# Will this change to a Trainium2 kernel pass its check?

The kernel runs 3 model parts in a row (bertb, ebf, cerebras) on the 8 cores of one Trainium2 chip. It is written with Tile and Bass and kept as a source tree under src/, which a build step joins into one file. The check builds it, runs it in the instruction-level simulator with the race detector on, and compares the outputs with a reference. The source before the change passes.

## The change

~~~diff
--- a/src/bertb/load.py
+++ b/src/bertb/load.py
@@ -10,8 +10,13 @@
 def projections(p):
     for name in ("k", "q", "v"):
         w, src = p.new("bertb.w" + name), p.ins["bertb_w_" + name][:, :].rearrange("(c k) n -> k c n", k=PARTS)
-        p.sp.dma_start(out=w[:, :, 0:64], in_=src[:, :, bass.ds(p.pid * 64, 64)])
-        p.sp.dma_start(out=w[:, :, 64:128], in_=src[:, :, bass.ds(p.pair * 64 + 512, 64)])
+        p.queue.dma_start(out=w[:, :, 0:64], in_=src[:, :, bass.ds(p.pid * 64, 64)])
+        p.queue.dma_start(out=w[:, :, 64:128], in_=src[:, :, bass.ds(p.pair * 64 + 512, 64)])
+def output_projection(p):
+    wo, src = p.new("bertb.wo"), p.ins["bertb_w_o"]
+    p.sp.dma_start(out=wo[0:64, :, :], in_=src[0:512, :].rearrange("(r d) n -> d r n", d=64))
+    for odd in range(2):
+        p.sp.dma_start(out=wo[64:128, odd::2, :], in_=src[512:768, :].rearrange("(r d) n -> d r n", d=64))
 def residuals(p):
     for part, lo in ((MAIN, SPLIT), (HEAD, 0)):
         p.sp.dma_start(out=p.new("bertb.x_" + part.name)[:], in_=p.ins["bertb_x"][bass.ds(p.pid * part.rows + lo, part.rows), :])
--- a/src/bertb/mix.py
+++ b/src/bertb/mix.py
@@ -5,12 +5,12 @@
     return exchange.Round(p, [p.new("bertb.mixT_" + part.name)[:] for part in (MAIN, HEAD)]).open()
 def send(p, r, part):
     r.all_to_all(p.get("bertb.stage_" + part.name)[:], "R p (S t) -> S p R t", t=part.rows)
-def project(p, bank, stream, part, wide):
+def project(p, bank, part, wide):
     name, n, mixT = part.name, part.rows, p.get("bertb.mixT_" + part.name)
     ps = wide.next([1024], parts=n)
     terms = [(p.get("ident")[:n, :n], p.get("bertb.x_" + name)[:]), bank.term(p, "b_o", n)]
-    wo = [stream.take(f"bertb.wo{i}") for i in range(2)]
-    rows(p, ps, terms + [(mixT[:, r, :], wo[r // 4][:, r % 4, :]) for r in range(8)], D)
+    wo = p.get("bertb.wo")
+    rows(p, ps, terms + [(mixT[:, r, :], wo[:, r, :]) for r in range(8)], D)
     return ps
 def normal(p, part, ps):
     norm.normal_rows(p, p.new("bertb.z_" + part.name), ps, part.rows)
--- a/src/bertb/plan.py
+++ b/src/bertb/plan.py
@@ -25,17 +25,9 @@
     for name in ("b_o", "b_down", "g_m", "b_m"):
         bank.add(name, "bertb_" + name, 0, D)
     return bank
-def wo_source(half):
-    def source(p):
-        src, r0 = p.ins["bertb_w_o"], 4 * half
-        out = [((slice(0, 64), slice(None), slice(None)), src[r0 * 64 : (r0 + 4) * 64, :].rearrange("(r d) n -> d r n", d=64))]
-        shared = src[512 + r0 * 32 : 512 + r0 * 32 + 128, :].rearrange("(r d) n -> d r n", d=64)
-        return out + [((slice(64, 128), slice(odd, 4, 2), slice(None)), shared) for odd in range(2)]
-    return source
 def loads():
-    out = [Load(f"bertb.wo{i}", [4, D], wo_source(i)) for i in range(2)]
-    out += [Load("bertb.up", [KC * FF], packed_source("bertb_w_up", 4), slots=4)]
-    return out + [Load(f"bertb.down{i}", [KC, D], rows_source("bertb_w_down", i * KC, KC)) for i in range(4)]
+    up = Load("bertb.up", [KC * FF], packed_source("bertb_w_up", 4), slots=4)
+    return [up] + [Load(f"bertb.down{i}", [KC, D], rows_source("bertb_w_down", i * KC, KC)) for i in range(4)]
 def bufs():
     b = []
     def add(key, free, first, last, dtype=BF16, **kw):
@@ -46,6 +38,7 @@
         add(name, [KC, 128], "b.load", "b.qkv")
     for name in ("qT", "kA", "kB"):
         add(name, [TOKENS], "b.load", "b.attn")
+    add("wo", [8, D], "b.load", "b.mix")
     add("qB", [TOKENS // 2], "b.qkv", "b.attn")
     add("v", [QT, 128], "b.qkv", "b.attn")
     add("p", [TOKENS], "b.attn", "b.attn", slots=3)
--- a/src/cerebras/attention.py
+++ b/src/cerebras/attention.py
@@ -5,17 +5,24 @@
 def emit(p, cols, ring):
     qT, kT, v, stage = (p.get("cerebras.qT"), p.get("cerebras.kT"), p.get("cerebras.v"), p.new("cerebras.stage"))
     causal, shared = p.get("cerebras.causal"), p.get("cerebras.causal_b")
-    units = [(qT[:, 0, t * PARTS : (t + 1) * PARTS], 0, causal[:, t, :], [(4 * t, None)]) for t in range(QT)]
-    units.append((p.get("cerebras.qB")[:], 1, shared[:], [(0, constants.EVEN), (4, constants.ODD)]))
-    for q, head, mask, places in units:
-        s, probs, pT, scratch, mix = (ring.next([TOKENS]), p.new("cerebras.p"), p.new("cerebras.pT"), p.new("cerebras.s"), p.new("cerebras.mix"))
-        p.pe.matmul(s[:], lhsT=q, rhs=kT[:, head, :], start=True, stop=True)
-        total = exp_rows_biased(p, probs[:], s[:], mask, scratch[:], PARTS, scratch[:])
-        transpose_probs(p, ring, probs, pT[:], PARTS, PARTS, range(QT), "dve")
-        o = ring.next([PARTS])
+    units = [(p.get("cerebras.qB")[:], 1, shared[:], [(0, constants.EVEN), (4, constants.ODD)])]
+    units += [(qT[:, 0, t * PARTS : (t + 1) * PARTS], 0, causal[:, t, :], [(4 * t, None)]) for t in range(QT)]
+    probs, totals, scores = ([], [], [])
+    for q, head, mask, _ in units:
+        scores.append(ring.next([TOKENS]))
+        p.pe.matmul(scores[-1][:], lhsT=q, rhs=kT[:, head, :], start=True, stop=True)
+    for (q, head, mask, _), s in zip(units, scores):
+        probs.append(p.new("cerebras.p"))
+        totals.append(exp_rows_biased(p, probs[-1][:], s[:], mask, PARTS))
+    outs = []
+    for (q, head, mask, _), x in zip(units, probs):
+        pT, o = p.new("cerebras.pT"), ring.next([PARTS])
+        transpose_probs(p, ring, x, pT[:], PARTS, PARTS, range(QT), "dve")
         weighted_rows(p, o[:], lambda i: pT[:, i, :], lambda i: v[:, i, head * 128 : (head + 1) * 128], QT)
+        outs.append(o)
+    for (q, head, mask, places), o, total in zip(units, outs, totals):
+        mix, oT = p.new("cerebras.mix"), ring.next([PARTS], BF16)
         p.dve.tensor_scalar(out=mix[:], in0=o[:], scalar1=inverse(p, total, PARTS), scalar2=None, op0=ALU.mult)
-        oT = ring.next([PARTS], BF16)
         p.pe.transpose(oT[:], mix[:], p.get("ident")[:])
         for at, keep in places:
             put(p, stage[:, at : at + 4, head, :], oT[:].rearrange("p (s t) -> p s t", t=OWN), cols.col(p, f"v{head}"), keep)
--- a/src/cerebras/plan.py
+++ b/src/cerebras/plan.py
@@ -65,7 +65,6 @@
         add(name, [2, TOKENS], "qkv", "attn")
     add("qB", [PARTS], "qkv", "attn")
     add("v", [QT, 256], "qkv", "attn")
-    add("s", [TOKENS], "attn", "attn", F32, slots=3)
     add("p", [TOKENS], "attn", "attn", slots=3)
     add("pT", [QT, PARTS], "attn", "attn", slots=3)
     add("mix", [PARTS], "attn", "attn", slots=3)
--- a/src/common/constants.py
+++ b/src/common/constants.py
@@ -28,7 +28,7 @@
     p.pool.memset(p.new("neg_half")[:], -0.5)
 def load_masks(p):
     table = p.nc.inline_tensor(mask_table(), name="core_masks")
-    p.sp.dma_start(out=p.new("masks")[:], in_=table[bass.ds(p.pid, 1), :, :].rearrange("a p c -> (a p) c"))
+    p.queue.dma_start(out=p.new("masks")[:], in_=table[bass.ds(p.pid, 1), :, :].rearrange("a p c -> (a p) c"))
 def mask(p, column, lo=0, hi=PARTS, n=1):
     return p.get("masks")[lo:hi, column : column + n]
 
--- a/src/common/program.py
+++ b/src/common/program.py
@@ -6,9 +6,9 @@
         self.flip = 0
     def stage(self, name):
         self.arena.now = name
-    def read_index(self):
-        self.pid = self.sp.partition_id()
-        self.pair = self.nc.s_assert_within(self.pid >> 1, 0, 3)
+    def read_index(self, engine):
+        pid = engine.partition_id()
+        self.pid, self.pair, self.queue = pid, self.nc.s_assert_within(pid >> 1, 0, 3), engine
     def evac_engine(self):
         self.flip ^= 1
         return "dve" if self.flip else "act"
--- a/src/common/softmax.py
+++ b/src/common/softmax.py
@@ -1,9 +1,9 @@
 from src.common.types import ALU, AF, BF16, F32, PARTS
-def exp_rows_biased(p, probs, scores, bias, scratch, rows, flat):
+def exp_rows_biased(p, probs, scores, bias, rows):
     top = p.small.tile([PARTS, 1], F32, name="top")
-    p.dve.tensor_tensor_reduce(out=scratch, in0=scores, in1=bias, op0=ALU.add, op1=ALU.min, scale=-1.0, scalar=1e30, accum_out=top[:rows, :])
+    p.dve.tensor_tensor_reduce(out=scores, in0=scores, in1=bias, op0=ALU.add, op1=ALU.min, scale=-1.0, scalar=1e30, accum_out=top[:rows, :])
     total = p.small.tile([PARTS, 1], F32, name="total")
-    p.act.activation(probs, flat, AF.Exp, bias=top[:rows, :], scale=-1.0, accum_out=total[:rows, :])
+    p.act.activation(probs, scores, AF.Exp, bias=top[:rows, :], scale=-1.0, accum_out=total[:rows, :])
     return total[:rows, :]
 def inverse(p, total, rows):
     inv = p.small.tile([PARTS, 1], F32, name="inv")
--- /dev/null
+++ b/src/common/warm.py
@@ -0,0 +1,5 @@
+def warm(p, n, bank):
+    ps, moving = p.arena.banks(bank, [512], name="warm"), p.get("ident")[:].unsqueeze(1).to_broadcast([128, 4, 128])
+    for _ in range(n):
+        p.pe.matmul(ps[:].rearrange("p (a b) -> p a b", a=4), lhsT=p.get("ident")[:], rhs=moving, start=True, stop=True)
+
--- a/src/ebf/attention.py
+++ b/src/ebf/attention.py
@@ -22,10 +22,10 @@
     c, pos = h // 2, stream.take(f"ebf.pos{h // 6}")
     q, k_all = p.get("ebf.qO" if h % 2 else "ebf.qE"), p.get("ebf.k_all")[:].rearrange("p r (c t) -> p r c t", t=OWN)
     halves = lambda x: x.rearrange("p (i t) -> p i t", i=2)
-    s, probs, scratch = ring.next([2, 512], parts=COLS), p.new("ebf.p"), p.new("ebf.s")
+    s, probs = ring.next([2, 512], parts=COLS), p.new("ebf.p")
     for i in range(2):
         p.pe.matmul(s[:, i, :HALF], lhsT=q[:, c, :], rhs=k_all[:, 4 * i : 4 * i + 4, c, :], start=True, stop=True)
-    total = exp_rows_biased(p, probs[:], s[:, :, :HALF], halves(pos[:, h % 6, :]), halves(scratch[:]), COLS, scratch[:])
+    total = exp_rows_biased(p, halves(probs[:]), s[:, :, :HALF], halves(pos[:, h % 6, :]), COLS)
     if h % 6 == 5:
         stream.done(f"ebf.pos{h // 6}")
     return probs, total
--- a/src/ebf/plan.py
+++ b/src/ebf/plan.py
@@ -22,8 +22,8 @@
 def loads():
     out = [Load("ebf." + key, [KC * D], packed_source("ebf_w_" + key[1])) for key in ("wk", "wv", "wq")]
     out += [Load(f"ebf.in{2 - i}", [KC, FF], packed_cols_source("ebf_w_in", (1 - i) * FF, FF), slots=2) for i in range(2)]
-    out += [Load(f"ebf.out{i}", [KC, D], rows_source("ebf_w_out", i * KC, KC)) for i in range(2)]
-    out += [Load(f"ebf.pos{i}", [HEADS // 2, TOKENS], position_source(i), parts=COLS) for i in range(2)]
+    pos = [Load(f"ebf.pos{i}", [HEADS // 2, TOKENS], position_source(i), parts=COLS) for i in range(2)]
+    out += pos[:1] + [Load(f"ebf.out{i}", [KC, D], rows_source("ebf_w_out", i * KC, KC)) for i in range(2)] + pos[1:]
     half = lambda i: Load(f"ebf.merge{i}", [KC, D], rows_source("ebf_w_merge", i * KC, KC))
     out += [half(1), Load("ebf.wo", [KC * D], packed_source("ebf_w_o")), half(0)]
     out += [Load("ebf.mup", [KC * FF], packed_source("ebf_w_mup", 2), slots=2)]
@@ -41,7 +41,7 @@
         return out + [(rows(HALO + OWN, COLS), view(0, HALO)[:, :, bass.ds(before, TOKENS)])]
     return source
 def taps():
-    cols = Columns("taps", "b.load", "b.qkv", "e.attn")
+    cols = Columns("taps", "b.load", "b.mix", "b.ffn")
     cols.add("taps", TAPS * FC, matrix("ebf_taps"))
     cols.add("merge_taps", MERGE_TAPS * FC, matrix("ebf_merge_taps"))
     return cols
@@ -49,19 +49,19 @@
     b = []
     def add(key, free, first, last, dtype=BF16, **kw):
         b.append(Buf("ebf." + key, free, dtype, first, last, **kw))
-    add("diag", [TAPS * FC, 128], "b.attn", "e.attn")
-    add("merge_diag", [MERGE_TAPS * FC, 128], "b.attn", "e.merge")
+    add("diag", [TAPS * FC, 128], "b.ffn", "e.attn")
+    add("merge_diag", [MERGE_TAPS * FC, 128], "b.ffn", "e.merge")
     add("z", [D], "e.front", "e.front", parts=OWN)
     add("ends", [2, KC, HALO], "e.front", "e.front")
-    add("edges", [8, 2 * KC * HALO], "b.ffn", "e.kv")
+    add("edges", [8, 2 * KC * HALO], "e.front", "e.kv")
     add("pick", [2, KC * HALO, 8], "e.kv", "e.kv", F32)
     add("halo", [2, KC * HALO], "e.kv", "e.kv", F32)
     add("hA", [KC, COLS], "e.front", "e.kv")
     add("hG", [KC, COLS], "e.front", "e.gate")
     add("k_own", [KC, OWN], "e.kv", "e.kv")
     add("v_own", [D], "e.kv", "e.kv", parts=OWN)
-    add("k_all", [8, KC * OWN], "b.ffn", "e.attn")
-    add("v_all", [8, D], "b.ffn", "e.attn", parts=OWN)
+    add("k_all", [8, KC * OWN], "e.front", "e.attn")
+    add("v_all", [8, D], "e.front", "e.attn", parts=OWN)
     add("qE", [KC, COLS], "b.attn", "e.attn")
     add("qO", [KC, COLS], "b.attn", "e.attn")
     add("gate", [FC, COLS], "e.gate", "e.attn")
@@ -70,7 +70,6 @@
     add("gated", [FC, NEAR], "e.attn", "e.attn")
     add("pair", [FC, NEAR], "e.attn", "e.merge")
     add("merged", [FC, OWN], "e.attn", "e.merge")
-    add("s", [TOKENS], "e.attn", "e.attn", F32, parts=COLS, slots=2)
     add("p", [TOKENS], "e.attn", "e.attn", parts=COLS, slots=2)
     add("pT", [8, COLS], "e.attn", "e.attn", parts=OWN, slots=2)
     add("mix", [D], "e.attn", "e.merge", parts=COLS)
--- a/src/schedule.py
+++ b/src/schedule.py
@@ -23,6 +23,8 @@
 from src.common.program import Program
 from src.common.stream import Stream
 from src.common.types import BF16
+from src.common.warm import warm
+from src.common.weave import Filler
 from src.common.weave import run as run_all
 from src.common.weave import weave
 from src.ebf import attention as ebf_attention
@@ -68,27 +70,28 @@
             cerebras(p, stream, cols[2], banks[2], narrow, spreads[1])
 def load(p, stream, cols, banks, taps):
     bertb_load.inputs(p)
-    p.read_index()
+    p.read_index(p.act)
     bertb_load.projections(p)
+    cols[0].load(p, p.act)
+    constants.load_masks(p)
     constants.emit(p)
     bertb_qkv.clear(p)
+    warm(p, 8, 5)
+    bertb_load.output_projection(p)
+    stream.start()
+    p.read_index(p.sp)
     taps.load(p, p.pool)
-    cols[0].load(p, p.sp)
-    constants.load_masks(p)
-    stream.start()
-    bertb_load.residuals(p)
     for b in banks:
         b.emit(p, p.pool)
     cols[1].load(p, p.pool)
     cols[2].load(p, p.sp)
+    bertb_load.residuals(p)
 def bertb(p, stream, cols, bank, taps, narrow, wide):
     p.stage("b.qkv")
     bertb_qkv.emit(p, cols[0], narrow)
-    taps.turn(p, 7)
     p.stage("b.attn")
     r, lanes = bertb_mix.open_round(p), Lanes(p, "bertb")
     ebf_front.clear_queries(p)
-    ebf_front.diagonals(p, taps, "ebf.diag", "taps", TAPS * FC, FC)
     for part in PARTS_HERE:
         p.new("bertb.mix_" + part.name)
         p.new("bertb.stage_" + part.name)
@@ -96,34 +99,37 @@
     bertb_mix.send(p, r, MAIN)
     bertb_mix.send(p, r, HEAD)
     r.close()
-    ebf_front.diagonals(p, taps, "ebf.merge_diag", "merge_taps", MERGE_TAPS * FC, FC)
     p.stage("b.mix")
     bertb_qkv.spread_norm_rows(p, bank, narrow)
-    cols[1].turn(p, 3)
-    cols[2].turn(p, 3)
-    bertb_mix.normal(p, MAIN, bertb_mix.project(p, bank, stream, MAIN, wide))
-    rows = bertb_mix.project(p, bank, stream, HEAD, wide)
-    stream.done("bertb.wo0", "bertb.wo1")
+    for c in (taps, cols[1], cols[2]):
+        c.turn(p, 3)
+    bertb_mix.normal(p, MAIN, bertb_mix.project(p, bank, MAIN, wide))
+    rows = bertb_mix.project(p, bank, HEAD, wide)
     bertb_mix.turn(p, cols[0], MAIN, narrow)
     bertb_mix.normal(p, HEAD, rows)
     p.stage("b.ffn")
+    ebf_front.diagonals(p, taps, "ebf.diag", "taps", TAPS * FC, FC)
     run_all(bertb_ffn.up(p, cols[0], stream, MAIN, narrow))
     bertb_mix.turn(p, cols[0], HEAD, narrow)
+    run_all(bertb_ffn.up(p, cols[0], stream, HEAD, narrow))
+    stream.done("bertb.up")
+    stream.hold()
     run_all(bertb_ffn.down_main(p, bank, stream, wide))
+    ebf_front.diagonals(p, taps, "ebf.merge_diag", "merge_taps", MERGE_TAPS * FC, FC)
 def ebf(p, stream, all_cols, banks, narrow, wide, spread):
     cols, bank = all_cols[1], banks[1]
+    p.stage("e.front")
     y0 = [bertb_out.tensor(p, part) for part in PARTS_HERE]
     r = ebf_kv.open_round(p, bertb_out.places(*y0))
     spread.emit(p, p.nc.inline_tensor(cerebras_tables.average(64), name="average64"))
-    p.stage("e.front")
     ebf_front.normal(p)
-    run_all(bertb_ffn.up(p, all_cols[0], stream, HEAD, narrow))
-    stream.done("bertb.up")
-    stream.hold()
-    ebf_front.own(p, r, cols, narrow)
+    head = Filler(bertb_ffn.down_head(p, banks[0], stream, BankRing(p.arena, [2, 3], "h"), spread))
+    head.some(22)
+    few = BankRing(p.arena, [0, 1], "k")
+    ebf_front.own(p, r, cols, few)
     p.stage("e.kv")
-    arrived = ebf_kv.emit(p, r, cols, bank, stream, wide, narrow)
-    run_all(bertb_ffn.down_head(p, banks[0], stream, narrow, spread))
+    arrived = ebf_kv.emit(p, r, cols, bank, stream, wide, few)
+    head.rest()
     stream.done(*(f"bertb.down{i}" for i in range(4)))
     ebf_front.halo(p, cols)
     ebf_gate.queries(p, cols, stream, narrow)
@@ -140,7 +146,6 @@
     cerebras_tables.consts(p)
     ebf_merge.finish(p, cols, stream, BankRing(p.arena, [2, 3, 4, 5], "m"))
     bertb_out.store(p, *y0)
-    stream.hold()
     p.stage("e.mlp")
     ebf_mlp.emit(p, cols, bank, stream, wide, narrow)
 def cerebras(p, stream, cols, bank, narrow, spread):
@@ -148,17 +153,20 @@
     y1_rows = ebf_out.rows(p)
     r = cerebras_front.open_round(p, y1_rows)
     spread.emit(p, p.nc.inline_tensor(cerebras_tables.average(32), name="average32"))
-    stream.resume(cerebras_front.emit(p, r, narrow))
+    cerebras_front.emit(p, r, narrow)
+    warm(p, 20, 7)
     cerebras_front.spread(p, cols)
     p.stage("c.qkv")
+    cerebras_qkv.emit(p, cols, stream, narrow)
     ebf_out.send(p, r)
-    cerebras_qkv.emit(p, cols, stream, narrow)
     cerebras_front.residual(p, y1_rows)
     p.stage("c.attn")
     cerebras_attention.emit(p, cols, narrow)
     cerebras_mix.send(p, r)
+    warm(p, 16, 7)
     p.stage("c.mix")
     cerebras_mix.emit(p, r, cols, bank, stream, narrow, spread)
+    warm(p, 16, 7)
     p.stage("c.ffn")
     ebf_out.store(p, y1_rows)
     cerebras_ffn.emit(p, r, cols, stream, BankRing(p.arena, [0, 1], "f"))
~~~

## Review

The diff reorders src/schedule.py, adds a Filler around down_head, moves or drops stream calls, and adds warm on fixed banks 5 and 7. How are the rings narrow and wide, the arena and the stream set up in src/schedule.py, and in what order do the stages stand around the hunks?

~~~text
$ cat -n src/schedule.py | sed -n '36,115p'
36	from src.ebf.config import FC, MERGE_TAPS, TAPS
37	STAGES = ["b.load", "b.qkv", "b.attn", "b.mix", "b.ffn", "e.front", "e.kv", "e.gate", "e.attn", "e.merge", "e.mlp"]
38	STAGES += ["c.front", "c.qkv", "c.attn", "c.mix", "c.ffn", "c.out"]
39	ENGINES = {getattr(mybir.EngineType, name) for name in ("PE", "Activation", "DVE", "Pool", "SP")}
40	def hand_over():
41	    return [
42	        Buf("y0.main", [768], BF16, "b.ffn", "e.merge", parts=96),
43	        Buf("y0.head", [384], BF16, "e.kv", "e.merge"),
44	        Buf("y1.own", [768], BF16, "e.mlp", "c.qkv", parts=96),
45	    ]
46	def all_loads():
47	    return bertb_plan.loads() + ebf_plan.loads() + cerebras_plan.loads()
48	def run(tc, ins, outs):
49	    cols = [bertb_plan.columns(), ebf_plan.columns(), cerebras_plan.columns()]
50	    banks = [bertb_plan.row_bank(), ebf_plan.row_bank(), cerebras_plan.row_bank()]
51	    bufs = constants.bufs(STAGES[0], STAGES[-1]) + Stream.bufs(STAGES[0], STAGES[-1]) + hand_over()
52	    bufs += bertb_plan.bufs() + ebf_plan.bufs() + cerebras_plan.bufs()
53	    taps = ebf_plan.taps()
54	    spreads = Blocked("average64", 64, 768, "b.ffn", "e.kv"), Blocked("average32", 32, 1536, "c.front", "c.ffn")
55	    for x in (*cols, *banks, taps, *spreads):
56	        bufs += x.bufs()
57	    arena = Arena(tc, STAGES, bufs)
58	    with tc.sbuf_pool(name="small", bufs=6) as small, tc.sbuf_pool(name="arena", bufs=1) as sbuf, tc.psum_pool(name="banks", bufs=1) as psum:
59	        arena.open(sbuf, psum)
60	        p = Program(tc, ins, outs, arena)
61	        p.small = small
62	        stream = Stream(p, all_loads())
63	        narrow, wide = BankRing(arena, [0, 1, 2, 3], "n"), BankRing(arena, [4, 6], "w")
64	        with tc.manual_schedule(engines=ENGINES):
65	            load(p, stream, cols, banks, taps)
66	            bertb(p, stream, cols, banks[0], taps, narrow, wide)
67	            ebf(p, stream, cols, banks, narrow, wide, spreads[0])
68	            cerebras(p, stream, cols[2], banks[2], narrow, spreads[1])
69	def load(p, stream, cols, banks, taps):
70	    bertb_load.inputs(p)
71	    p.read_index()
72	    bertb_load.projections(p)
73	    constants.emit(p)
74	    bertb_qkv.clear(p)
75	    taps.load(p, p.pool)
76	    cols[0].load(p, p.sp)
77	    constants.load_masks(p)
78	    stream.start()
79	    bertb_load.residuals(p)
80	    for b in banks:
81	        b.emit(p, p.pool)
82	    cols[1].load(p, p.pool)
83	    cols[2].load(p, p.sp)
84	def bertb(p, stream, cols, bank, taps, narrow, wide):
85	    p.stage("b.qkv")
86	    bertb_qkv.emit(p, cols[0], narrow)
87	    taps.turn(p, 7)
88	    p.stage("b.attn")
89	    r, lanes = bertb_mix.open_round(p), Lanes(p, "bertb")
90	    ebf_front.clear_queries(p)
91	    ebf_front.diagonals(p, taps, "ebf.diag", "taps", TAPS * FC, FC)
92	    for part in PARTS_HERE:
93	        p.new("bertb.mix_" + part.name)
94	        p.new("bertb.stage_" + part.name)
95	    bertb_attention.emit(p, cols[0], lanes, bertb_attention.units(MAIN) + bertb_attention.units(HEAD))
96	    bertb_mix.send(p, r, MAIN)
97	    bertb_mix.send(p, r, HEAD)
98	    r.close()
99	    ebf_front.diagonals(p, taps, "ebf.merge_diag", "merge_taps", MERGE_TAPS * FC, FC)
100	    p.stage("b.mix")
101	    bertb_qkv.spread_norm_rows(p, bank, narrow)
102	    cols[1].turn(p, 3)
103	    cols[2].turn(p, 3)
104	    bertb_mix.normal(p, MAIN, bertb_mix.project(p, bank, stream, MAIN, wide))
105	    rows = bertb_mix.project(p, bank, stream, HEAD, wide)
106	    stream.done("bertb.wo0", "bertb.wo1")
107	    bertb_mix.turn(p, cols[0], MAIN, narrow)
108	    bertb_mix.normal(p, HEAD, rows)
109	    p.stage("b.ffn")
110	    run_all(bertb_ffn.up(p, cols[0], stream, MAIN, narrow))
111	    bertb_mix.turn(p, cols[0], HEAD, narrow)
112	    run_all(bertb_ffn.down_main(p, bank, stream, wide))
113	def ebf(p, stream, all_cols, banks, narrow, wide, spread):
114	    cols, bank = all_cols[1], banks[1]
115	    y0 = [bertb_out.tensor(p, part) for part in PARTS_HERE]
~~~

Line 63 gives narrow banks 0 to 3 and wide banks 4 and 6; line 58 gives the pool small bufs=6. The diff holds scores and outs across loops of the ring handed to cerebras_attention. How does the Arena object of lines 57 to 63, which src/common/arena.py is likely to define, place tiles and rotate banks?

~~~text
$ cat -n src/common/arena.py | sed -n '1,80p'
1	import random
2	from src.common.types import BANK, F32, PARTS, width
3	SBUF_BYTES = 192 * 1024 - 512
4	class Buf:
5	    def __init__(self, key, free, dtype, first, last, parts=PARTS, slots=1, at=None):
6	        self.key, self.free, self.dtype, self.parts, self.slots, self.at = key, list(free), dtype, parts, slots, at
7	        self.first, self.last = first, last
8	        size = width(dtype)
9	        for n in free:
10	            size *= n
11	        self.slot_bytes = -(-size // 32) * 32
12	        self.bytes = self.slot_bytes * slots
13	class Arena:
14	    def __init__(self, tc, stages, bufs):
15	        self.tc, self.order = tc, {name: i for i, name in enumerate(stages)}
16	        self.bufs, self.turn, self.live, self.now = {}, {}, {}, stages[0]
17	        for b in bufs:
18	            assert b.key not in self.bufs, b.key
19	            self.bufs[b.key] = b
20	        self._place()
21	    def _life(self, b):
22	        return self.order[b.first], self.order[b.last]
23	    def _place(self):
24	        todo = [b for b in self.bufs.values() if b.at is None]
25	        rng, span = random.Random(1), lambda b: self._life(b)[1] - self._life(b)[0] + 1
26	        for attempt in range(400):
27	            wobble = {b.key: rng.uniform(1 - attempt / 400, 1 + attempt / 400) for b in todo}
28	            steps = 2 + attempt % 6
29	            order = sorted(todo, key=lambda b: (-span(b) // steps, -b.bytes * wobble[b.key]))
30	            spot = self._first_fit(order)
31	            if spot:
32	                for b in todo:
33	                    b.at = spot[b.key]
34	                return
35	        load = {s: sum(b.bytes for b in self.bufs.values() if self._life(b)[0] <= i <= self._life(b)[1]) for s, i in self.order.items()}
36	        raise AssertionError(f"no room in {SBUF_BYTES} bytes; bytes in use by stage: {load}")
37	    def _first_fit(self, order):
38	        placed = [(*self._life(b), b.at, b.at + b.bytes) for b in self.bufs.values() if b.at is not None]
39	        spot = {}
40	        for b in order:
41	            s, e = self._life(b)
42	            assert s <= e, b.key
43	            at = 0
44	            for lo, hi in sorted((lo, hi) for first, last, lo, hi in placed if first <= e and s <= last):
45	                if at + b.bytes <= lo:
46	                    break
47	                at = max(at, hi)
48	            if at + b.bytes > SBUF_BYTES:
49	                return None
50	            spot[b.key] = at
51	            placed.append((s, e, at, at + b.bytes))
52	        return spot
53	    def table(self):
54	        rows = sorted((b for b in self.bufs.values() if b.at is not None), key=lambda b: (self._life(b)[0], b.at))
55	        return "\n".join(f"{b.key:24s} {b.at:7d} +{b.bytes:6d} {b.first}..{b.last}" for b in rows)
56	    def open(self, sbuf, psum):
57	        self.sbuf, self.psum = sbuf, psum
58	    def new(self, key):
59	        b = self.bufs[key]
60	        first, last = self._life(b)
61	        assert first <= self.order[self.now] <= last, f"{key} is planned for {b.first}..{b.last}, not for {self.now}"
62	        turn = self.turn[key] = (self.turn.get(key, -1) + 1) % b.slots
63	        name = key.replace(".", "_")
64	        t = self.sbuf.tile([b.parts, *b.free], b.dtype, name=f"{name}_{turn}", offset=b.at + turn * b.slot_bytes)
65	        self.live[key] = t
66	        return t
67	    def get(self, key):
68	        assert self.order[self.now] <= self._life(self.bufs[key])[1], f"{key} is used in {self.now}, after its last stage"
69	        return self.live[key]
70	    def banks(self, bank, free, dtype=F32, parts=PARTS, name="ps"):
71	        size = width(dtype)
72	        for n in free:
73	            size *= n
74	        assert bank * BANK + size <= 8 * BANK, (name, bank, free)
75	        return self.psum.tile([parts, *free], dtype, name=f"{name}_b{bank}", offset=bank * BANK)
76	class BankRing:
77	    def __init__(self, arena, banks, name):
78	        self.arena, self.list, self.name, self.n = arena, list(banks), name, 0
79	    def next(self, free, dtype=F32, parts=PARTS):
80	        bank = self.list[self.n % len(self.list)]
~~~

Line 80 of src/common/arena.py takes the next bank by counter, and lines 75 and 64 place the arena's tiles at fixed offsets; the lines end before the counter moves. The diff calls transpose_probs with that ring: how many banks does it take, and what else does src/common/softmax.py run?

~~~text
$ cat -n src/common/softmax.py | sed -n '1,45p'
1	from src.common.types import ALU, AF, BF16, F32, PARTS
2	def exp_rows_biased(p, probs, scores, bias, scratch, rows, flat):
3	    top = p.small.tile([PARTS, 1], F32, name="top")
4	    p.dve.tensor_tensor_reduce(out=scratch, in0=scores, in1=bias, op0=ALU.add, op1=ALU.min, scale=-1.0, scalar=1e30, accum_out=top[:rows, :])
5	    total = p.small.tile([PARTS, 1], F32, name="total")
6	    p.act.activation(probs, flat, AF.Exp, bias=top[:rows, :], scale=-1.0, accum_out=total[:rows, :])
7	    return total[:rows, :]
8	def inverse(p, total, rows):
9	    inv = p.small.tile([PARTS, 1], F32, name="inv")
10	    p.dve.reciprocal(inv[:rows, :], total)
11	    return inv[:rows, :]
12	def transpose_probs(p, ring, probs, out, rows, parts, tiles, engine):
13	    ps = ring.next([len(tiles), rows], BF16, parts)
14	    for i, t in enumerate(tiles):
15	        p.pe.transpose(ps[:, i, :], probs[:rows, t * parts : (t + 1) * parts], p.get("ident")[:rows, :rows])
16	    if engine == "dve":
17	        p.dve.tensor_copy(out, ps[:])
18	    else:
19	        p.act.copy(out, ps[:])
20	def weighted_rows(p, out, probs_t, values, tiles):
21	    for i in range(tiles):
22	        p.pe.matmul(out, lhsT=probs_t(i), rhs=values(i), start=i == 0, stop=i == tiles - 1)
~~~

With the ring of src/common/arena.py line 80 seen, the live tiles per unit of the cerebras attention matter. How does the old plan size p, and where do QT, TOKENS and OWN come from?

~~~text
$ grep -rnE 'QT\b.*=|TOKENS.*=|OWN\b.*=|slots=|tensor\(p, part|y0\.|bertb_ffn|class Filler|def some|def rest|def hold|def resume|def done|def start|warm' src
src/ebf/config.py:1:TOKENS, D, HEADS, HD, FF = 768, 768, 12, 64, 1536
src/ebf/config.py:3:OWN, HALO = 96, 4
src/ebf/front.py:6:    norm.normal_rows(p, p.new("ebf.z"), p.get("y0.main"), OWN)
src/ebf/merge.py:5:def start(p, bank, stream, banks):
src/ebf/merge.py:8:    terms = [(p.get("ident")[:OWN, :OWN], p.get("y0.main")[:]), bank.term(p, "b_merge", OWN)]
src/ebf/plan.py:24:    out += [Load(f"ebf.in{2 - i}", [KC, FF], packed_cols_source("ebf_w_in", (1 - i) * FF, FF), slots=2) for i in range(2)]
src/ebf/plan.py:26:    out += [Load(f"ebf.pos{i}", [HEADS // 2, TOKENS], position_source(i), parts=COLS) for i in range(2)]
src/ebf/plan.py:29:    out += [Load("ebf.mup", [KC * FF], packed_source("ebf_w_mup", 2), slots=2)]
src/ebf/plan.py:73:    add("s", [TOKENS], "e.attn", "e.attn", F32, parts=COLS, slots=2)
src/ebf/plan.py:74:    add("p", [TOKENS], "e.attn", "e.attn", parts=COLS, slots=2)
src/ebf/plan.py:75:    add("pT", [8, COLS], "e.attn", "e.attn", parts=OWN, slots=2)
src/ebf/out.py:4:    return p.nc.dram_tensor("y1_rows", [TOKENS, D], BF16)[:, :].rearrange("(r q) f -> q r f", q=OWN)
src/ebf/out.py:8:    p.sp.dma_start(out=p.outs[1].rearrange("(r q) f -> q r f", q=OWN), in_=rows)
src/schedule.py:4:from src.bertb import ffn as bertb_ffn
src/schedule.py:42:        Buf("y0.main", [768], BF16, "b.ffn", "e.merge", parts=96),
src/schedule.py:43:        Buf("y0.head", [384], BF16, "e.kv", "e.merge"),
src/schedule.py:110:    run_all(bertb_ffn.up(p, cols[0], stream, MAIN, narrow))
src/schedule.py:112:    run_all(bertb_ffn.down_main(p, bank, stream, wide))
src/schedule.py:115:    y0 = [bertb_out.tensor(p, part) for part in PARTS_HERE]
src/schedule.py:120:    run_all(bertb_ffn.up(p, all_cols[0], stream, HEAD, narrow))
src/schedule.py:126:    run_all(bertb_ffn.down_head(p, banks[0], stream, narrow, spread))
src/common/arena.py:5:    def __init__(self, key, free, dtype, first, last, parts=PARTS, slots=1, at=None):
src/common/stream.py:8:    def __init__(self, key, shape, source, parts=PARTS, slots=1):
src/common/stream.py:26:        return [Buf("ring", [SLOT // 2], BF16, first, last, slots=SLOTS, at=0)]
src/common/stream.py:27:    def start(self):
src/common/stream.py:51:    def done(self, *keys):
src/common/stream.py:57:    def hold(self):
src/common/stream.py:59:    def resume(self, after=None):
src/common/weave.py:4:class Filler:
src/common/weave.py:7:    def some(self, n):
src/common/weave.py:11:    def rest(self):
src/cerebras/config.py:1:TOKENS, D, HEADS, HD, FF = 256, 1536, 12, 128, 6144
src/cerebras/config.py:3:OWN, BLOCKS, SPAN = 32, 4, 384
src/cerebras/config.py:4:FF_OWN = FF // 8
src/cerebras/config.py:6:QT = TOKENS // 128
src/cerebras/tables.py:19:        p.pool.affine_select(out=causal[:, t, :], in_=causal[:, t, :], pattern=[[-1, TOKENS]], base=t * PARTS, channel_multiplier=1, compare_op=ALU.is_ge, fill=MASKED)
src/cerebras/plan.py:21:    own = lambda p: [(None, p.ins["cerebras_b_up"][bass.ds(p.pid * FF_OWN, FF_OWN)].rearrange("(c f) -> c f", f=PARTS))]
src/cerebras/plan.py:42:        view = p.ins["cerebras_w_down"][bass.ds(p.pid * FF_OWN, FF_OWN), :].rearrange("(c k) n -> k c n", k=PARTS)
src/cerebras/plan.py:68:    add("s", [TOKENS], "attn", "attn", F32, slots=3)
src/cerebras/plan.py:69:    add("p", [TOKENS], "attn", "attn", slots=3)
(55 lines in all)
~~~

transpose_probs takes one bank (src/common/softmax.py line 13); QT is 256 // 128 = 2, so three units. With four banks, o of unit 2 and oT of unit 0 could meet banks of o 0 and o 1. On which engine does put run, and how does the ring advance?

~~~text
$ grep -rnE 'self\.n\b|self\.arena\.banks|def put|put\(|p\.(act|dve|pool)\..*keep|evac|engine ==|STAGE|\bring\.next|BankRing' src
src/ebf/kv.py:2:from src.common.linear import evac, features, rows
src/ebf/kv.py:12:        ps = ring.next([OWN])
src/ebf/kv.py:14:        evac(p, k_own[:, m, :], ps[:], bias=cols.col(p, "b_k", m))
src/ebf/kv.py:19:    evac(p, v_own[:], ps[:, :D])
src/ebf/mlp.py:2:from src.common.linear import evac, features, rows, transpose_halves
src/ebf/mlp.py:12:        ps = ring.next([OWN])
src/ebf/mlp.py:14:        evac(p, hid[:, m, :], ps[:], bias=cols.col(p, "b_mup", m), func=AF.Silu)
src/ebf/merge.py:1:from src.common.linear import evac, features, rows_pieces, transpose_chunks
src/ebf/merge.py:15:    evac(p, mixT[:], transpose_chunks(p, ring, p.get("ebf.mix"), COLS, KC, packed=KC)[:])
src/ebf/merge.py:17:        out = ring.next([NEAR])
src/ebf/merge.py:20:        evac(p, pair[:, m, :], out[:], bias=cols.col(p, "b_o", m))
src/ebf/gate.py:2:from src.common.linear import cuts, evac, features, rows, transpose_halves
src/ebf/gate.py:8:        ps = ring.next([COLS])
src/ebf/gate.py:12:            evac(p, p.get(key)[half, m, :], ps[half, :], bias=cols.col(p, "b_q", m, lo, lo + 64), scale=SCALE)
src/ebf/gate.py:20:        evac(p, both[:, i * D : (i + 1) * D], ps[:, :D], func=AF.Gelu_apprx_tanh)
src/ebf/gate.py:26:        ps = ring.next([COLS])
src/ebf/gate.py:28:        evac(p, gate[:, m, :], ps[:], bias=cols.col(p, "b_in", m), func=AF.Gelu_apprx_tanh)
src/ebf/gate.py:48:        ps = ring.next([4, NEAR])
src/ebf/gate.py:57:        ps = ring.next([NEAR])
src/ebf/gate.py:59:        evac(p, pair[:, KC + m, :], ps[:], bias=cols.col(p, "b_out", m))
src/ebf/gate.py:71:        ps = ring.next([3, OWN])
src/ebf/gate.py:77:        evac(p, merged[:, lo : lo + 3, :], ps[:])
src/ebf/attention.py:1:from src.common.arena import BankRing
src/ebf/attention.py:8:    rings = BankRing(p.arena, [2, 4], "es"), BankRing(p.arena, [6], "et"), BankRing(p.arena, [7], "eo")
src/ebf/attention.py:25:    s, probs, scratch = ring.next([2, 512], parts=COLS), p.new("ebf.p"), p.new("ebf.s")
src/ebf/attention.py:33:    o, v_all = ring.next([HD], parts=COLS), p.get("ebf.v_all")
src/schedule.py:20:from src.common.arena import Arena, BankRing, Buf
src/schedule.py:37:STAGES = ["b.load", "b.qkv", "b.attn", "b.mix", "b.ffn", "e.front", "e.kv", "e.gate", "e.attn", "e.merge", "e.mlp"]
src/schedule.py:38:STAGES += ["c.front", "c.qkv", "c.attn", "c.mix", "c.ffn", "c.out"]
src/schedule.py:51:    bufs = constants.bufs(STAGES[0], STAGES[-1]) + Stream.bufs(STAGES[0], STAGES[-1]) + hand_over()
src/schedule.py:57:    arena = Arena(tc, STAGES, bufs)
src/schedule.py:63:        narrow, wide = BankRing(arena, [0, 1, 2, 3], "n"), BankRing(arena, [4, 6], "w")
src/schedule.py:134:    pair = BankRing(p.arena, [0, 1], "g")
src/schedule.py:141:    ebf_merge.finish(p, cols, stream, BankRing(p.arena, [2, 3, 4, 5], "m"))
src/schedule.py:164:    cerebras_ffn.emit(p, r, cols, stream, BankRing(p.arena, [0, 1], "f"))
src/common/norm.py:15:    ps = ring.next([2])
src/common/norm.py:33:    if engine == "dve":
src/common/arena.py:76:class BankRing:
src/common/arena.py:78:        self.arena, self.list, self.name, self.n = arena, list(banks), name, 0
src/common/arena.py:80:        bank = self.list[self.n % len(self.list)]
(96 lines in all)
~~~

The lines of that search stopped before any src/cerebras hit, so neither the engine of put nor the ring's counter step was shown. The diff edits src/cerebras/attention.py around put. Which engine reads oT there, and does the unchanged part take banks elsewhere?

~~~text
$ cat -n src/cerebras/attention.py | sed -n '1,40p'
1	from src.cerebras.config import OWN, QT, TOKENS
2	from src.common import constants
3	from src.common.softmax import exp_rows_biased, inverse, transpose_probs, weighted_rows
4	from src.common.types import ALU, BF16, PARTS
5	def emit(p, cols, ring):
6	    qT, kT, v, stage = (p.get("cerebras.qT"), p.get("cerebras.kT"), p.get("cerebras.v"), p.new("cerebras.stage"))
7	    causal, shared = p.get("cerebras.causal"), p.get("cerebras.causal_b")
8	    units = [(qT[:, 0, t * PARTS : (t + 1) * PARTS], 0, causal[:, t, :], [(4 * t, None)]) for t in range(QT)]
9	    units.append((p.get("cerebras.qB")[:], 1, shared[:], [(0, constants.EVEN), (4, constants.ODD)]))
10	    for q, head, mask, places in units:
11	        s, probs, pT, scratch, mix = (ring.next([TOKENS]), p.new("cerebras.p"), p.new("cerebras.pT"), p.new("cerebras.s"), p.new("cerebras.mix"))
12	        p.pe.matmul(s[:], lhsT=q, rhs=kT[:, head, :], start=True, stop=True)
13	        total = exp_rows_biased(p, probs[:], s[:], mask, scratch[:], PARTS, scratch[:])
14	        transpose_probs(p, ring, probs, pT[:], PARTS, PARTS, range(QT), "dve")
15	        o = ring.next([PARTS])
16	        weighted_rows(p, o[:], lambda i: pT[:, i, :], lambda i: v[:, i, head * 128 : (head + 1) * 128], QT)
17	        p.dve.tensor_scalar(out=mix[:], in0=o[:], scalar1=inverse(p, total, PARTS), scalar2=None, op0=ALU.mult)
18	        oT = ring.next([PARTS], BF16)
19	        p.pe.transpose(oT[:], mix[:], p.get("ident")[:])
20	        for at, keep in places:
21	            put(p, stage[:, at : at + 4, head, :], oT[:].rearrange("p (s t) -> p s t", t=OWN), cols.col(p, f"v{head}"), keep)
22	def put(p, out, x, bias, keep):
23	    if keep is None:
24	        p.dve.tensor_scalar(out=out, in0=x, scalar1=bias, scalar2=None, op0=ALU.add)
25	    else:
26	        p.dve.tensor_scalar(out=out, in0=x, scalar1=bias, scalar2=constants.mask(p, keep), op0=ALU.add, op1=ALU.mult)
~~~

put runs on the DVE (src/cerebras/attention.py lines 24 and 26), so oT of unit 0 would need o 1 freed by a DVE multiply that stands behind put on the DVE. How does the library release a tile when another is placed at its offset, and does manual_schedule keep engine order?

~~~text
$ grep -rnE 'def manual_schedule|manual_schedule|overlap|last_use|last use|released|stale|deadlock' docs
(library or docs, not printed)
~~~

The docs hit at docs/SKILL.md line 167 names tile offsets and manual_schedule. Does 02-tile.md say when an earlier tile at the same offset is freed, and if manual_schedule keeps program order?

~~~text
$ grep -rnE 'offset=|manual_schedule|release|deadlock|cycle of waits|program order' docs/trainium-docs/programming-models/02-tile.md
(library or docs, not printed)
~~~

02-tile.md lines 48 and 184 say that a first write waits for the last use of tiles written earlier on its bytes, and that listed engines issue in written order. What do the lines around 48 say of a tile when a later tile is written on its bytes?

~~~text
$ cat -n docs/trainium-docs/programming-models/02-tile.md | sed -n '46,68p'
(library or docs, not printed)
~~~

The order rule of 02-tile.md line 184 holds for the five engines in src/schedule.py line 39. Lines 80 onward of src/common/arena.py still decide whether one bank passes per call. Does next advance the counter by one and place the tile at that bank?

~~~text
$ cat -n src/common/arena.py | sed -n '76,90p'
76	class BankRing:
77	    def __init__(self, arena, banks, name):
78	        self.arena, self.list, self.name, self.n = arena, list(banks), name, 0
79	    def next(self, free, dtype=F32, parts=PARTS):
80	        bank = self.list[self.n % len(self.list)]
81	        self.n += 1
82	        return self.arena.banks(bank, free, dtype, parts, f"{self.name}{len(free)}")
~~~

Line 81 of src/common/arena.py advances by one bank per call, so oT 0 falls on the bank of o 1. A stage assertion could refuse the kernel earlier: which tiles does bertb_ffn, moved by the diff, take in up and down_head?

~~~text
$ cat -n src/bertb/ffn.py | sed -n '1,60p'
1	from src.bertb.config import D, FC, HEAD, KC, MAIN
2	from src.common import norm
3	from src.common.linear import evac, features, rows_pieces
4	from src.common.types import AF
5	def up(p, cols, stream, part, ring):
6	    name, n = part.name, part.rows
7	    hT, hid = p.get("bertb.hT_" + name), p.new("bertb.hid_" + name)
8	    w = stream.take("bertb.up")[:].rearrange("q (c n) -> q c n", c=KC)
9	    for m in range(FC):
10	        ps = ring.next([n])
11	        features(p, ps[:], lambda k: w[:, k, m * 128 : (m + 1) * 128], lambda k: hT[:, k, :], KC)
12	        evac(p, hid[:, m, :], ps[:], bias=cols.col(p, "b_up", m), func=AF.Gelu_apprx_tanh)
13	        yield
14	def down_main(p, bank, stream, wide):
15	    n, hT, hid = MAIN.rows, p.get("bertb.hT_main"), p.get("bertb.hid_main")
16	    ps, w = wide.next([1024], parts=n), [stream.take(f"bertb.down{i}") for i in range(4)]
17	    terms = [bank.term(p, "b_down", n)] + [(hid[:, k, :], w[k // KC][:, k % KC, :]) for k in range(FC)]
18	    yield from rows_pieces(p, ps, terms, D, residual(p, hT))
19	    mean, rstd = norm.row_stats(p, [ps[:, 0:384], ps[:, 384:768]], n)
20	    gain, bias = p.get("bertb.gain"), p.get("bertb.bias")
21	    norm.normalize_affine(p, p.new("y0.main")[:], ps[:, :D], mean, rstd, gain[:n, :], bias[:n, :], p.new("bertb.t_main")[:])
22	def residual(p, hT):
23	    for c in range(KC):
24	        first = -(-(512 - c) // KC)
25	        for lo, hi in ((0, first), (first, 128)):
26	            yield hT[:, c, :], p.get("ident")[:, lo:hi], slice(KC * lo + c, KC * (hi - 1) + c + 1, KC)
27	def down_head(p, bank, stream, ring, spread):
28	    n, hT, hid = HEAD.rows, p.get("bertb.hT_head"), p.get("bertb.hid_head")
29	    ps, w = ring.next([512]), [stream.take(f"bertb.down{i}") for i in range(4)]
30	    ones, row = bank.term(p, "b_down", n)
31	    terms = [(ones, lambda cols: row[:, cols])]
32	    terms += [(hid[:, k, :], lambda cols, k=k: w[k // KC][:, k % KC, cols]) for k in range(FC)]
33	    out = ps[:, : spread.span]
34	    pieces = spread.rows(p, out, terms)
35	    next(pieces)
36	    for c in range(KC):
37	        per = spread.span // KC
38	        for j in range(spread.blocks):
39	            tile = out[j * n : (j + 1) * n, c :: KC]
40	            p.pe.matmul(tile, lhsT=hT[:, c, :], rhs=p.get("ident")[:, j * per : (j + 1) * per], start=False, stop=False, skip_group_check=True, tile_position=(0, j * n))
41	    yield from pieces
42	    mean, rstd = norm.spread_stats(p, ring, out, p.get(spread.key)[:])
43	    gain, bias, t = p.get("bertb.gain_head"), p.get("bertb.bias_head"), p.new("bertb.t_head")
44	    norm.normalize_affine(p, p.new("y0.head")[:], out, mean, rstd, gain[:], bias[:], t[:])
~~~

The stage limits of src/common/arena.py lines 61 and 68 apply to the moved calls, and src/bertb/plan.py, changed in the diff, sets those of the bertb tiles. Which first and last stages do its buffers carry, against the move of up HEAD to b.ffn and of down_head to e.front?

~~~text
$ cat -n src/bertb/plan.py | sed -n '39,85p'
39	def bufs():
40	    b = []
41	    def add(key, free, first, last, dtype=BF16, **kw):
42	        b.append(Buf("bertb." + key, free, dtype, first, last, **kw))
43	    add("x", [QT, D], "b.load", "b.qkv")
44	    add("xT", [KC, TOKENS], "b.qkv", "b.qkv")
45	    for name in ("wq", "wk", "wv"):
46	        add(name, [KC, 128], "b.load", "b.qkv")
47	    for name in ("qT", "kA", "kB"):
48	        add(name, [TOKENS], "b.load", "b.attn")
49	    add("qB", [TOKENS // 2], "b.qkv", "b.attn")
50	    add("v", [QT, 128], "b.qkv", "b.attn")
51	    add("p", [TOKENS], "b.attn", "b.attn", slots=3)
52	    add("stats", [12], "b.attn", "b.attn", F32)
53	    add("pT", [QT, 128], "b.attn", "b.attn", slots=2)
54	    add("gain", [D], "b.mix", "b.ffn")
55	    add("bias", [D], "b.mix", "b.ffn")
56	    for name in ("gain_head", "bias_head"):
57	        add(name, [D // 2], "b.mix", "e.kv")
58	    for part, end in ((MAIN, "b.ffn"), (HEAD, "e.kv")):
59	        name, spread = part.name, part is HEAD
60	        add("mix_" + name, [part.tiles, 128], "b.attn", "b.attn")
61	        add("stage_" + name, [part.tiles * 128], "b.attn", "b.mix")
62	        add("mixT_" + name, [8, part.rows], "b.attn", "b.mix")
63	        add("x_" + name, [D], "b.load", "b.mix", parts=part.rows)
64	        add("z_" + name, [D], "b.mix", "b.ffn", parts=part.rows)
65	        add("hT_" + name, [KC, part.rows], "b.mix", end)
66	        add("hid_" + name, [FC, part.rows], "b.ffn", end)
67	        add("t_" + name, [D // 2 if spread else D], "e.kv" if spread else "b.ffn", end, F32, parts=128 if spread else part.rows)
68	    return b
~~~

bertb_ffn takes y0.head and t_head last, and their stages begin at e.kv; whether some(22) stops before them was not shown. The bank cycle in cerebras attention is closed by printed lines. Does the check on the changed kernel end in a deadlock?

## Verdict

1. The change splits each cerebras attention unit into separate loops. Three units run (QT = 256 // 128 = 2, plus qB), on narrow banks 0 to 3 (src/schedule.py 63). Before, each o was multiplied into mix before its oT was taken.
2. BankRing.next moves one bank per call (src/common/arena.py 79-82). From position n, scores take n, n+1, n+2; o and transpose bank follow per unit: o0 n+3, t0 n+4, o1 n+5, t1 n+6, o2 n+7, t2 n+8; then oT0 n+9. Modulo 4, o2 meets o0, and oT0 meets o1.
3. docs/trainium-docs/programming-models/02-tile.md 48: a first write waits for the last use of the earlier tile on those bytes; 184: the engines listed at src/schedule.py 39 keep written order.
4. o2 on o0: the PE waits for the DVE multiply of o0, which needs only earlier work. No cycle there.
5. oT0 on o1: the PE transpose waits for the DVE multiply of o1. On the DVE that multiply stands behind put of unit 0, which reads oT0 (src/cerebras/attention.py 24, 26). Put waits for the transpose: a cycle. This weighs most.
6. Still open: SBUF placement, the stream order and hold calls, the SP and ACT queues, warm banks 5 and 7, and whether head.some(22) stays before y0.head and t_head (first stage e.kv). None was seen to fail; a stage assertion would end the build before the cycle.

Forecast: deadlock.

## The check

~~~text
tile_stack_bertb_ebf_cerebras.py: 44 modules, 1641 lines
E   concourse.bass_interp.DeadlockException: Deadlock detected!
E   Tile n1_b3_3508 (needed by I-3512, InstMatmult from src/cerebras/attention.py:26) is waiting for a slot of tag 'offset=6144 bytes=2048 bufs=1 align_bytes=32' of pool 'banks' (bufs=1); all of that tag's slots are held by n1_b3_3492.
E   If the tiles on a line above must be live at the same time, raise bufs= for their tag or give some of them another tag.
E   If tiles on the same bytes must be live at the same time, give one of them other bytes, for example with offset= or a larger ring window.
Core 0 deadlocked waiting for tile slot n1_b3_3508 (space=PSUM, bytes=262144, tag=Some("offset=6144 bytes=2048 bufs=1 align_bytes=32_banks_101")) in I-3512
(cores stuck: [0]; every core's waits and its program are in check.log)
1 failed
~~~

## Finding the cause

The check stopped at the build: n1_b3_3508, needed by the matmult at src/cerebras/attention.py line 26, waits for n1_b3_3492 on bank 3. Which tile does line 26 write, and what do the lines before it leave live on that bank?

~~~text
$ cat -n src/cerebras/attention.py | sed -n '5,35p'
5	def emit(p, cols, ring):
6	    qT, kT, v, stage = (p.get("cerebras.qT"), p.get("cerebras.kT"), p.get("cerebras.v"), p.new("cerebras.stage"))
7	    causal, shared = p.get("cerebras.causal"), p.get("cerebras.causal_b")
8	    units = [(p.get("cerebras.qB")[:], 1, shared[:], [(0, constants.EVEN), (4, constants.ODD)])]
9	    units += [(qT[:, 0, t * PARTS : (t + 1) * PARTS], 0, causal[:, t, :], [(4 * t, None)]) for t in range(QT)]
10	    probs, totals, scores = ([], [], [])
11	    for q, head, mask, _ in units:
12	        scores.append(ring.next([TOKENS]))
13	        p.pe.matmul(scores[-1][:], lhsT=q, rhs=kT[:, head, :], start=True, stop=True)
14	    for (q, head, mask, _), s in zip(units, scores):
15	        probs.append(p.new("cerebras.p"))
16	        totals.append(exp_rows_biased(p, probs[-1][:], s[:], mask, PARTS))
17	    outs = []
18	    for (q, head, mask, _), x in zip(units, probs):
19	        pT, o = p.new("cerebras.pT"), ring.next([PARTS])
20	        transpose_probs(p, ring, x, pT[:], PARTS, PARTS, range(QT), "dve")
21	        weighted_rows(p, o[:], lambda i: pT[:, i, :], lambda i: v[:, i, head * 128 : (head + 1) * 128], QT)
22	        outs.append(o)
23	    for (q, head, mask, places), o, total in zip(units, outs, totals):
24	        mix, oT = p.new("cerebras.mix"), ring.next([PARTS], BF16)
25	        p.dve.tensor_scalar(out=mix[:], in0=o[:], scalar1=inverse(p, total, PARTS), scalar2=None, op0=ALU.mult)
26	        p.pe.transpose(oT[:], mix[:], p.get("ident")[:])
27	        for at, keep in places:
28	            put(p, stage[:, at : at + 4, head, :], oT[:].rearrange("p (s t) -> p s t", t=OWN), cols.col(p, f"v{head}"), keep)
29	def put(p, out, x, bias, keep):
30	    if keep is None:
31	        p.dve.tensor_scalar(out=out, in0=x, scalar1=bias, scalar2=None, op0=ALU.add)
32	    else:
33	        p.dve.tensor_scalar(out=out, in0=x, scalar1=bias, scalar2=constants.mask(p, keep), op0=ALU.add, op1=ALU.mult)
~~~

Line 26 should be the transpose into oT of unit 0, to be confirmed against the waits in the log. What do the lines on I-3512 and n1_b3_3492 say in check.log?

~~~text
$ grep -rnE '3492|3508|I-3512' check.log
2:Core 0, ins I-3513, InstTensorScalarPtr from src/cerebras/attention.py:33 deadlocked waiting for instruction I-3512, InstMatmult from src/cerebras/attention.py:26 to complete in instruction I-3513
3:Core 0, ins I-3514, InstTensorScalarPtr from src/cerebras/attention.py:33 deadlocked waiting for instruction I-3512, InstMatmult from src/cerebras/attention.py:26 to complete in instruction I-3514
8:Core 0, ins I-3520, InstMatmult from src/cerebras/attention.py:26 deadlocked waiting for instruction I-3512, InstMatmult from src/cerebras/attention.py:26 to start in instruction I-3520
396:Core 0, ins I-3632, InstMatmult from src/common/norm.py:16 deadlocked waiting for instruction I-3512, InstMatmult from src/cerebras/attention.py:26 to start in instruction I-3632
400:Core 0, ins I-3633, InstTensorCopy from src/common/norm.py:17 deadlocked waiting for instruction I-3512, InstMatmult from src/cerebras/attention.py:26 to start in instruction I-3633
1130:Core 0, ins I-3822, BassTilePoolBoundary (release boundary of pool banks) from src/schedule.py:60 deadlocked waiting for instruction I-3512, InstMatmult from src/cerebras/attention.py:26 to complete in instruction I-3822
1394:Core 0, ins I-3823, BassTilePoolBoundary (release boundary of pool arena) from src/schedule.py:60 deadlocked waiting for instruction I-3512, InstMatmult from src/cerebras/attention.py:26 to complete in instruction I-3823
1522:Core 0, ins I-4017, BassTileRelease from test_sim_stack_bertb_ebf_cerebras.py::865 deadlocked waiting for instruction I-3512, InstMatmult from src/cerebras/attention.py:26 to complete in instruction I-4017
1903:Core 0, ins I-4456, BassTileRelease from test_sim_stack_bertb_ebf_cerebras.py::865 deadlocked waiting for instruction I-3512, InstMatmult from src/cerebras/attention.py:26 to complete in instruction I-4456
1904:Core 0, ins I-4457, BassTileRelease from test_sim_stack_bertb_ebf_cerebras.py::865 deadlocked waiting for instruction I-3512, InstMatmult from src/cerebras/attention.py:26 to complete in instruction I-4457
2023:Core 0 deadlocked waiting for tile slot n1_b3_3508 (space=PSUM, bytes=262144, tag=Some("offset=6144 bytes=2048 bufs=1 align_bytes=32_banks_101")) in instruction I-3512
2839:E   Tile n1_b3_3508 (needed by I-3512, InstMatmult from src/cerebras/attention.py:26) is waiting for a slot of tag 'offset=6144 bytes=2048 bufs=1 align_bytes=32' of pool 'banks' (bufs=1); all of that tag's slots are held by n1_b3_3492.
~~~

Line 26 writes oT from line 24, and check.log lists the two puts I-3513 and I-3514, which read it from line 33, stuck behind I-3512. Which instruction, listed with them in lines 1 to 12 of check.log, stands behind those puts?

~~~text
$ cat -n check.log | sed -n '1,12p'
1	INFO:   [tile-sched] seeded slot tags at schedule_block entry: 169
2	Core 0, ins I-3513, InstTensorScalarPtr from src/cerebras/attention.py:33 deadlocked waiting for instruction I-3512, InstMatmult from src/cerebras/attention.py:26 to complete in instruction I-3513
3	Core 0, ins I-3514, InstTensorScalarPtr from src/cerebras/attention.py:33 deadlocked waiting for instruction I-3512, InstMatmult from src/cerebras/attention.py:26 to complete in instruction I-3514
4	Core 0, ins I-3514, InstTensorScalarPtr from src/cerebras/attention.py:33 deadlocked waiting for instruction I-3513, InstTensorScalarPtr from src/cerebras/attention.py:33 to start in instruction I-3514
5	Core 0, ins I-3518, InstReciprocal from src/common/softmax.py:10 deadlocked waiting for instruction I-3514, InstTensorScalarPtr from src/cerebras/attention.py:33 to start in instruction I-3518
6	Core 0, ins I-3519, InstTensorScalarPtr from src/cerebras/attention.py:25 deadlocked waiting for instruction I-3518, InstReciprocal from src/common/softmax.py:10 to complete in instruction I-3519
7	Core 0, ins I-3520, InstMatmult from src/cerebras/attention.py:26 deadlocked waiting for instruction I-3519, InstTensorScalarPtr from src/cerebras/attention.py:25 to complete in instruction I-3520
8	Core 0, ins I-3520, InstMatmult from src/cerebras/attention.py:26 deadlocked waiting for instruction I-3512, InstMatmult from src/cerebras/attention.py:26 to start in instruction I-3520
9	Core 0, ins I-3521, InstTensorScalarPtr from src/cerebras/attention.py:31 deadlocked waiting for instruction I-3520, InstMatmult from src/cerebras/attention.py:26 to complete in instruction I-3521
10	Core 0, ins I-3521, InstTensorScalarPtr from src/cerebras/attention.py:31 deadlocked waiting for instruction I-3519, InstTensorScalarPtr from src/cerebras/attention.py:25 to start in instruction I-3521
11	Core 0, ins I-3525, InstReciprocal from src/common/softmax.py:10 deadlocked waiting for instruction I-3518, InstReciprocal from src/common/softmax.py:10 to start in instruction I-3525
12	Core 0, ins I-3525, InstReciprocal from src/common/softmax.py:10 deadlocked waiting for instruction I-3521, InstTensorScalarPtr from src/cerebras/attention.py:31 to start in instruction I-3525
~~~

The holder n1_b3_3492 has to be tied to a unit of src/cerebras/attention.py. Which later DVE line 25 multiplies are stuck in check.log?

~~~text
$ grep -rnE 'attention.py:25 deadlocked|attention.py:21 deadlocked|attention.py:20 deadlocked|attention.py:26 deadlocked|held by' check.log
6:Core 0, ins I-3519, InstTensorScalarPtr from src/cerebras/attention.py:25 deadlocked waiting for instruction I-3518, InstReciprocal from src/common/softmax.py:10 to complete in instruction I-3519
7:Core 0, ins I-3520, InstMatmult from src/cerebras/attention.py:26 deadlocked waiting for instruction I-3519, InstTensorScalarPtr from src/cerebras/attention.py:25 to complete in instruction I-3520
8:Core 0, ins I-3520, InstMatmult from src/cerebras/attention.py:26 deadlocked waiting for instruction I-3512, InstMatmult from src/cerebras/attention.py:26 to start in instruction I-3520
13:Core 0, ins I-3526, InstTensorScalarPtr from src/cerebras/attention.py:25 deadlocked waiting for instruction I-3525, InstReciprocal from src/common/softmax.py:10 to complete in instruction I-3526
14:Core 0, ins I-3527, InstMatmult from src/cerebras/attention.py:26 deadlocked waiting for instruction I-3526, InstTensorScalarPtr from src/cerebras/attention.py:25 to complete in instruction I-3527
15:Core 0, ins I-3527, InstMatmult from src/cerebras/attention.py:26 deadlocked waiting for instruction I-3520, InstMatmult from src/cerebras/attention.py:26 to start in instruction I-3527
2839:E   Tile n1_b3_3508 (needed by I-3512, InstMatmult from src/cerebras/attention.py:26) is waiting for a slot of tag 'offset=6144 bytes=2048 bufs=1 align_bytes=32' of pool 'banks' (bufs=1); all of that tag's slots are held by n1_b3_3492.
~~~

check.log lines 2 to 6 print the DVE side of the cycle: puts I-3513 and I-3514 wait for transpose I-3512, reciprocal I-3518 waits behind I-3514, multiply I-3519 waits for I-3518; the lines do not print I-3519's operand, yet the ring count names o 1. Does finishing every multiply before the first transpose cure it?

The message names n1_b3_3508, written by I-3512 at src/cerebras/attention.py line 26, and its holder n1_b3_3492. The change made four loops out of the old per-unit body. On the four-bank ring, from position n, o of unit 1 takes n+5 and oT of unit 0 takes n+9: the same bank, here 3. So the PE transpose into oT 0 waits for the last use of o 1, the multiply at line 25 in the next pass. In check.log, lines 2 to 6, that multiply I-3519 waits for reciprocal I-3518, which stands on the DVE behind put I-3514, which waits for I-3512. The hunk's last loop, lines 23 to 28, takes oT 0 before the multiply of o 1 and set this off.

~~~diff
--- a/src/cerebras/attention.py
+++ b/src/cerebras/attention.py
@@ -20,9 +20,12 @@
         transpose_probs(p, ring, x, pT[:], PARTS, PARTS, range(QT), "dve")
         weighted_rows(p, o[:], lambda i: pT[:, i, :], lambda i: v[:, i, head * 128 : (head + 1) * 128], QT)
         outs.append(o)
-    for (q, head, mask, places), o, total in zip(units, outs, totals):
-        mix, oT = p.new("cerebras.mix"), ring.next([PARTS], BF16)
-        p.dve.tensor_scalar(out=mix[:], in0=o[:], scalar1=inverse(p, total, PARTS), scalar2=None, op0=ALU.mult)
+    mixes = []
+    for o, total in zip(outs, totals):
+        mixes.append(p.new("cerebras.mix"))
+        p.dve.tensor_scalar(out=mixes[-1][:], in0=o[:], scalar1=inverse(p, total, PARTS), scalar2=None, op0=ALU.mult)
+    for (q, head, mask, places), mix in zip(units, mixes):
+        oT = ring.next([PARTS], BF16)
         p.pe.transpose(oT[:], mix[:], p.get("ident")[:])
         for at, keep in places:
             put(p, stage[:, at : at + 4, head, :], oT[:].rearrange("p (s t) -> p s t", t=OWN), cols.col(p, f"v{head}"), keep)
~~~

The build likely passes the cerebras attention: the multiplies of o 0, 1 and 2 stand on the DVE before any put, so each oT finds its bank free, and mix has three slots for three units. The run itself has not been seen, so a later fault in the moved stream or warm parts stays possible, though a pass is likelier.

~~~text
tile_stack_bertb_ebf_cerebras.py: 44 modules, 1644 lines
Relative error of output 0 in the simulator: 3.565e-03
Relative error of output 1 in the simulator: 5.371e-03
Relative error of output 2 in the simulator: 5.911e-03
1 passed
~~~

## Why

In src/cerebras/attention.py the changed last loop took oT of unit 0 at line 24, on the ring bank of o of unit 1. The transpose at line 26 (I-3512) waited for bank 3, held by n1_b3_3492; the ring count identifies that tile as o 1, which multiply I-3519 of the next pass reads, though the log lines print no operand. That multiply waited for reciprocal I-3518, behind put I-3514, which waited for I-3512: a cycle at the build. With all three multiplies ahead of the first oT, the only later edit, the check passed.

In these runs, the build failed where an oT's bank was held by an attention tile whose DVE reader stood behind that oT's own put, and passed where earlier attention tiles on each oT's bank had their DVE readers ahead of its put.

Read before the verdict: src/schedule.py:36-115, src/common/arena.py:1-80, src/common/softmax.py:1-45, src/cerebras/attention.py:1-40, docs/trainium-docs/programming-models/02-tile.md:46-68, src/common/arena.py:76-90, src/bertb/ffn.py:1-60, src/bertb/plan.py:39-85.
